# Will this change to a Trainium2 kernel pass its check?

The kernel runs 3 model parts in a row (bertl, olmo1, exaone) on the 8 cores of one Trainium2 chip. It is written with Tile and Bass and kept as a source tree under src/, which a build step joins into one file. The check builds it, runs it in the instruction-level simulator with the race detector on, and compares the outputs with a reference. The source before the change passes.

## The change

~~~diff
--- a/src/exaone/attention.py
+++ b/src/exaone/attention.py
@@ -39,11 +39,11 @@
     for b in range(B):
         for c in range(CHUNKS):
             nc.tensor.matmul(out[:, b * G : (b + 1) * G], t["e_v"][:, b, c, :], probs[c % 2][:, b, c // 2, :], start=False, stop=(b, c) == (B - 1, CHUNKS - 1))
-    rsum, mixT = cx.new("e_rsum"), cx.new("e_mixT")
+    rsum, mixT = cx.new("e_rsum"), t["e_mixT"]
     nc.vector.reciprocal(rsum[:], sums[:])
     for h in range(2):
         pick = lambda ap: ap.rearrange("e (b h l) -> e h l b", h=2, l=G // 2)[:, h]
-        nc.vector.tensor_tensor(mixT[h * E : (h + 1) * E], pick(out[:]), pick(rsum[:]), ALU.mult)
+        nc.vector.tensor_tensor(mixT[h * E : (h + 1) * E, :, :B], pick(out[:]), pick(rsum[:]), ALU.mult)
     yield
 def true_max(cx, banks, snew):
     nc, t = cx.nc, cx.t
--- a/src/exaone/config.py
+++ b/src/exaone/config.py
@@ -8,6 +8,7 @@
 CHUNKS = PAST // P
 HEADS = G + 1
 QKV = (G + 2) * E
+PAD = 32
 SPEC = {
     "exaone_w_q": (None, ALL), "exaone_w_k": (None, ALL), "exaone_w_v": (None, ALL), "exaone_w_o": (ALL, None),
     "exaone_k_past": (None, ALL, None, None), "exaone_v_past": (None, ALL, None, None),
--- a/src/exaone/ffn.py
+++ b/src/exaone/ffn.py
@@ -5,7 +5,7 @@
 from src.exaone.sums import partial, rms
 def gate(cx):
     nc, t = cx.nc, cx.t
-    act, hidT = cx.new("e_act"), cx.new("e_hidT")
+    act, hidT = cx.new("e_act"), t["e_hidT"][:, :, :B]
     banks = [cx.bank("l3", [P, KF, B]) for _ in range(2)]
     for n, bank in zip("gu", banks):
         w = t[f"e_w{n}"].rearrange("p k (m f) -> p k f m", f=KF)
@@ -13,11 +13,11 @@
             accumulate(cx, bank[:, f, :], [(w[:, k, f, :], t["e_x1T"][:, k, :]) for k in range(KD)])
         yield
     activation(cx, act[:], banks[0][:], ACT.Silu)
-    nc.vector.tensor_tensor(hidT[:], banks[1][:], act[:], ALU.mult)
+    nc.vector.tensor_tensor(hidT, banks[1][:], act[:], ALU.mult)
     yield
 def down(cx):
     t = cx.t
-    yield from partial(cx, 2, lambda at: [(t["e_hidT"][:, f, :], t["e_wdown"][:, f, at]) for f in range(KF)])
+    yield from partial(cx, 2, [(t["e_hidT"][:, f, :], t["e_wdown"][:, f, :]) for f in range(KF)])
 def finish(cx):
     nc, t = cx.nc, cx.t
     y = yield from rms(cx, 2, KD)
--- a/src/exaone/oproj.py
+++ b/src/exaone/oproj.py
@@ -2,7 +2,7 @@
 from src.exaone.config import G
 from src.exaone.sums import partial, rms
 def project(cx):
-    yield from partial(cx, 1, lambda at: [(cx.t["e_mixT"][:, l, :], cx.t["e_wo"][:, l, at]) for l in range(G // 2)])
+    yield from partial(cx, 1, [(cx.t["e_mixT"][:, l, :], cx.t["e_wo"][:, l, :]) for l in range(G // 2)])
 def norm(cx):
     nc, x1, x1T = cx.nc, cx.new("e_x1"), cx.new("e_x1T")
     y = yield from rms(cx, 1, 0)
--- a/src/exaone/plan.py
+++ b/src/exaone/plan.py
@@ -1,6 +1,6 @@
 from src.common.arena import bf, f32, ring
 from src.common.dims import P
-from src.exaone.config import B, CHUNKS, D, E, F, G, HEADS, KD, KF, QKV
+from src.exaone.config import B, CHUNKS, D, E, F, G, HEADS, KD, KF, PAD, QKV
 NVEC = 2 * KD
 def buffers():
     return [
@@ -50,15 +50,15 @@
         bf("e_pdiag", (B, G), *life, B),
         *ring(bf, "e_p", 2, (B, CHUNKS // 2, G), "gb1", "db"),
         f32("e_rsum", (B * G,), *life, E),
-        bf("e_mixT", (G // 2, B), *life),
-        bf("e_part", (D,), "gb2", "tail", B),
+        bf("e_mixT", (G // 2, PAD), *life),
+        bf("e_part", (D // 4,), "gb2", "tail"),
         bf("e_sqT", (KD, B), *life),
         f32("e_rstd", (2, B), *life),
         f32("e_y", (KD, B), "gb3", "tail"),
         f32("e_x1", (KD, B), "gb3", "tail"),
         bf("e_x1T", (KD, B), *life),
         bf("e_act", (KF, B), *life),
-        bf("e_hidT", (KF, B), *life),
+        bf("e_hidT", (KF, PAD), *life),
         bf("e_out", (D,), "db", "tail", B),
     ]
 def sum_in(cx, i):
--- a/src/exaone/qkv.py
+++ b/src/exaone/qkv.py
@@ -6,6 +6,8 @@
 def run(cx):
     nc, t = cx.nc, cx.t
     xT = cx.new("e_xT")
+    for n in ("e_mixT", "e_hidT"):
+        nc.gpsimd.memset(cx.new(n)[:], 0.0)
     nc.vector.tensor_copy(xT[:], summed(cx, 0))
     yield
     bank = cx.bank("l3", [B, QKV])
--- a/src/exaone/sums.py
+++ b/src/exaone/sums.py
@@ -3,20 +3,26 @@
 from src.common.dims import ALU, P
 from src.common.matmul import accumulate
 from src.common.norms import inverse_root
-from src.exaone.config import B, D, EPS, KD
+from src.exaone.config import B, D, EPS, KD, PAD
 from src.exaone.plan import sum_in
-def partial(cx, i, pairs_of):
+QUARTER = D // 4
+def partial(cx, i, pairs):
     nc, every = cx.nc, sum_in(cx, i)
-    part = every[:B, :] if i == 2 else cx.new("e_part")[:]
-    for n in range(4):
-        at = slice(n * 512, (n + 1) * 512)
-        bank = cx.bank("l3", [B, 512])
-        accumulate(cx, bank[:], pairs_of(at))
-        (nc.vector.tensor_copy, nc.scalar.copy)[n % 2](part[:, at], bank[:])
+    bank = cx.bank("l3", [P, QUARTER])
+    quads = [(slice(PAD * q, PAD * q + B), slice(QUARTER * q, QUARTER * (q + 1))) for q in range(4)]
+    for k, (lhsT, rhs) in enumerate(pairs):
+        for q, (_, at) in enumerate(quads):
+            out = bank[PAD * q : PAD * (q + 1), :]
+            cx.last_pe = nc.tensor.matmul(out, lhsT, rhs[:, at], start=k == 0, stop=k == len(pairs) - 1)
     if i == 2:
-        home.send(cx, lambda r: every[r * B : (r + 1) * B, :], part, every)
+        for q, (rows, at) in enumerate(quads):
+            (nc.vector.tensor_copy, nc.scalar.copy)[q % 2](every[:B, at], bank[rows, :])
+        home.send(cx, lambda r: every[r * B : (r + 1) * B, :], every[:B, :], every)
     else:
-        cx.ex.gather(every, part, "R b n -> S (R b) n")
+        part = cx.new("e_part")
+        nc.scalar.copy(part[:], bank[:])
+        for rows, at in quads:
+            cx.ex.gather(every[:, at], part[rows, :], "R b n -> S (R b) n")
     yield
 def summed(cx, i):
     bank = cx.bank("l3", [P, KD, B])
--- a/src/schedule.py
+++ b/src/schedule.py
@@ -130,10 +130,10 @@
     cx.enter("ga")
     o_load.down_weights(cx, 1)
     e_load.past(cx, "k")
-    lead(g0, 5)
+    lead(g0, 8)
     n1 = o_norm.run(cx, 1)
     lead(n1, 5)
-    lead(g0, 3)
+    lead(g0, 2)
     drain(n1)
     o_ffn.residual(cx, 1)
     e_load.vectors(cx)
~~~

## Review

The diff packs four quarter matmuls into one PSUM bank and pads e_mixT and e_hidT. This look opens src/exaone/sums.py to find how partial stands before the change, and which helpers set sends there.

~~~text
$ cat -n src/exaone/sums.py | sed -n '1,60p'
1	from src.common import home
2	from src.common.consts import fold_rhs
3	from src.common.dims import ALU, P
4	from src.common.matmul import accumulate
5	from src.common.norms import inverse_root
6	from src.exaone.config import B, D, EPS, KD
7	from src.exaone.plan import sum_in
8	def partial(cx, i, pairs_of):
9	    nc, every = cx.nc, sum_in(cx, i)
10	    part = every[:B, :] if i == 2 else cx.new("e_part")[:]
11	    for n in range(4):
12	        at = slice(n * 512, (n + 1) * 512)
13	        bank = cx.bank("l3", [B, 512])
14	        accumulate(cx, bank[:], pairs_of(at))
15	        (nc.vector.tensor_copy, nc.scalar.copy)[n % 2](part[:, at], bank[:])
16	    if i == 2:
17	        home.send(cx, lambda r: every[r * B : (r + 1) * B, :], part, every)
18	    else:
19	        cx.ex.gather(every, part, "R b n -> S (R b) n")
20	    yield
21	def summed(cx, i):
22	    bank = cx.bank("l3", [P, KD, B])
23	    view = sum_in(cx, i).rearrange("q (p k) -> q k p", k=KD)
24	    for k in range(KD):
25	        cx.nc.tensor.matmul(bank[:, k, :], view[:, k, :], fold_rhs(cx), start=True, stop=True)
26	    return bank
27	def rms(cx, i, gain):
28	    nc, t = cx.nc, cx.t
29	    y, sq, rstd = (cx.new(f"e_{n}") for n in ("y", "sqT", "rstd"))
30	    nc.scalar.copy(y[:], summed(cx, i))
31	    nc.vector.tensor_tensor(sq[:], y[:], y[:], ALU.mult)
32	    yield
33	    ms = cx.bank("l3", [P, B])
34	    accumulate(cx, ms[:], [(t["ones"][:], sq[:, k, :]) for k in range(KD)])
35	    nc.vector.tensor_scalar(rstd[:, 0], ms[:], 1.0 / D, EPS, ALU.mult, ALU.add)
36	    inverse_root(cx, rstd[:, 1], rstd[:, 0])
37	    nc.vector.tensor_tensor(y[:], y[:], rstd[:, 1].unsqueeze(1).to_broadcast([P, KD, B]), ALU.mult)
38	    nc.vector.tensor_tensor(y[:], y[:], t["e_vec"][:, gain : gain + KD].unsqueeze(2).to_broadcast([P, KD, B]), ALU.mult)
39	    return y
~~~

Those lines show partial calling cx.bank four times, with one group for each call, then a gather for i not 2 and home.send for i 2. This look asks where plan.py places e_part, e_mixT, e_hidT and their phases, and what sum_in returns.

~~~text
$ cat -n src/exaone/plan.py | sed -n '1,80p'
1	from src.common.arena import bf, f32, ring
2	from src.common.dims import P
3	from src.exaone.config import B, CHUNKS, D, E, F, G, HEADS, KD, KF, QKV
4	NVEC = 2 * KD
5	def buffers():
6	    return [
7	        bf("e_wqkv", (KD, QKV), "gb0", "gb1"),
8	        bf("e_k", (B, CHUNKS, E), "ga", "da"),
9	        bf("e_kT", (B, CHUNKS // 2, P), "ga", "gb2"),
10	        bf("e_v", (B, CHUNKS, E), "gb1", "gb3"),
11	        bf("e_wo", (G // 2, D), "gb2", "db"),
12	        bf("e_wg", (KD, KF * P), "gb3", "db"),
13	        bf("e_wu", (KD, KF * P), "db", "db"),
14	        bf("e_wdown", (KF, D), "db", "tail"),
15	        *tables(),
16	        *small(),
17	    ]
18	def tables():
19	    return [
20	        bf("e_vec16", (NVEC,), "ga", "ga"),
21	        f32("e_vec", (NVEC,), "ga", "tail"),
22	        *[bf(f"e_{n}16", (E,), "ga", "ga", B) for n in ("gq", "gk")],
23	        *[bf(f"e_{n}16", (E // 2,), "ga", "ga", B) for n in ("cos", "sin")],
24	        *[f32(f"e_rope{n}", (HEADS, 2, E // 2), "ga", "gb3", B) for n in "ab"],
25	        bf("e_delta", (B, G), "ga", "gb3", B),
26	        bf("e_sel", (B,), "ga", "gb3", B * G),
27	        bf("e_pick", (G,), "ga", "gb3", B * G),
28	        f32("e_ident32", (P,), "ga", "tail"),
29	    ]
30	def small():
31	    life = ("gb0", "tail")
32	    return [
33	        bf("e_xT", (KD, B), *life),
34	        f32("e_qkv", (QKV,), *life, B),
35	        f32("e_sq", (HEADS, E), "gb0", "gb2", B),
36	        f32("e_ms", (3, HEADS), *life, B),
37	        f32("e_rot", (HEADS, E), "gb0", "gb2", B),
38	        f32("e_qk", (HEADS, E), *life, B),
39	        bf("e_q2", (G, 2, E), "gb0", "gb2", B),
40	        bf("e_qT", (G, B), *life),
41	        bf("e_vnew", (E,), *life, B),
42	        f32("e_dot", (G, E), "gb1", "db", B),
43	        f32("e_snew", (4, G), *life, B),
44	        *ring(f32, "e_max", 2, (B * G,), *life),
45	        bf("e_max16", (B * G,), *life),
46	        f32("e_maxcol", (1,), *life, B * G),
47	        bf("e_maxdiag", (G,), *life, B * G),
48	        bf("e_negm", (G,), *life, B),
49	        bf("e_negdiag", (B, G), *life, B),
50	        bf("e_pdiag", (B, G), *life, B),
51	        *ring(bf, "e_p", 2, (B, CHUNKS // 2, G), "gb1", "db"),
52	        f32("e_rsum", (B * G,), *life, E),
53	        bf("e_mixT", (G // 2, B), *life),
54	        bf("e_part", (D,), "gb2", "tail", B),
55	        bf("e_sqT", (KD, B), *life),
56	        f32("e_rstd", (2, B), *life),
57	        f32("e_y", (KD, B), "gb3", "tail"),
58	        f32("e_x1", (KD, B), "gb3", "tail"),
59	        bf("e_x1T", (KD, B), *life),
60	        bf("e_act", (KF, B), *life),
61	        bf("e_hidT", (KF, B), *life),
62	        bf("e_out", (D,), "db", "tail", B),
63	    ]
64	def sum_in(cx, i):
65	    return cx.t["in_n" if i == 1 else "in_d"][:]
~~~

Which files lie below src, so that the arena, the exchange, the bank helper and the schedule can be opened?

~~~text
$ wc -l src/*
    1 src/NAME
   39 src/bertl/attention.py
   17 src/bertl/config.py
   37 src/bertl/ffn.py
   31 src/bertl/finish.py
   37 src/bertl/load.py
   40 src/bertl/oproj.py
   48 src/bertl/plan.py
   24 src/bertl/qkv.py
  206 src/build.py
   10 src/common/act.py
   83 src/common/arena.py
   40 src/common/consts.py
   25 src/common/context.py
   11 src/common/dims.py
   19 src/common/exchange.py
   13 src/common/home.py
    4 src/common/inbox.py
   21 src/common/matmul.py
   30 src/common/norms.py
   18 src/common/order.py
   16 src/common/pipe.py
   14 src/common/softmax.py
   32 src/common/stream.py
   68 src/exaone/attention.py
   15 src/exaone/config.py
   33 src/exaone/ffn.py
   12 src/exaone/keys.py
   52 src/exaone/load.py
   11 src/exaone/oproj.py
   65 src/exaone/plan.py
   38 src/exaone/qkv.py
   39 src/exaone/sums.py
    8 src/main.py
   45 src/olmo1/attention.py
   22 src/olmo1/config.py
   64 src/olmo1/entry.py
   41 src/olmo1/ffn.py
   25 src/olmo1/finish.py
   57 src/olmo1/load.py
   34 src/olmo1/norm.py
   64 src/olmo1/plan.py
  191 src/schedule.py
 1700 total
~~~

Lines 53 to 62 of plan.py give e_mixT and e_hidT the phases gb0 to tail, and e_part gb2 to tail on B partitions; sum_in returns in_n or in_d. The list shows 43 files. How does arena.py place these, and what does new allocate?

~~~text
$ cat -n src/common/arena.py | sed -n '1,80p'
1	from dataclasses import dataclass
2	from src.common.dims import BF16, F32, P
3	SBUF_BYTES = 212480
4	BANK_BYTES = 2048
5	ALIGN = 64
6	POWERS = (0.25, 0.5, 0.75, 1, 1.25, 1.5, 2, 3)
7	@dataclass
8	class Buf:
9	    name: str
10	    free: tuple
11	    dtype: object
12	    first: str
13	    last: str
14	    parts: int = P
15	    offset: int = -1
16	    @property
17	    def nbytes(self):
18	        n = 4 if self.dtype == F32 else 2
19	        for d in self.free:
20	            n *= d
21	        return -(-n // ALIGN) * ALIGN
22	def pack(bufs, stages):
23	    at = {s: i for i, s in enumerate(stages)}
24	    life = lambda b: at[b.last] - at[b.first] + 1
25	    tries = [fit(sorted(bufs, key=lambda b: -(b.nbytes**p) * life(b) ** q), at) for p in POWERS for q in (0, *POWERS)]
26	    top, offsets = min(tries, key=lambda x: x[0])
27	    for b in bufs:
28	        b.offset = offsets[b.name]
29	    return top
30	def fit(order, at):
31	    placed, offsets = [], {}
32	    for b in order:
33	        lo, hi = at[b.first], at[b.last]
34	        assert lo <= hi, b.name
35	        pos = 0
36	        for start, end in sorted((s, e) for s, e, first, last in placed if first <= hi and lo <= last):
37	            if pos + b.nbytes <= start:
38	                break
39	            pos = max(pos, end)
40	        offsets[b.name] = pos
41	        placed.append((pos, pos + b.nbytes, lo, hi))
42	    return max(end for _, end, _, _ in placed), offsets
43	class Arena:
44	    def __init__(self, tc, stack, bufs, stages, rings):
45	        self.plan = {b.name: b for b in bufs}
46	        assert len(self.plan) == len(bufs), "two buffers of one name"
47	        used = pack(bufs, stages)
48	        assert used <= SBUF_BYTES, f"the plan needs {used} bytes a partition"
49	        self.sbuf = stack.enter_context(tc.sbuf_pool(name="arena", bufs=1))
50	        self.psum = stack.enter_context(tc.psum_pool(name="banks", bufs=1))
51	        self.rings, self.turn, self.count = rings, dict.fromkeys(rings, 0), 0
52	        self.stages, self.stage = stages, 0
53	    def enter(self, stage):
54	        assert self.stages.index(stage) >= self.stage, stage
55	        self.stage = self.stages.index(stage)
56	    def alive(self, name):
57	        b = self.plan[name]
58	        assert self.stages.index(b.first) <= self.stage <= self.stages.index(b.last), (name, self.stages[self.stage])
59	        return b
60	    def new(self, name):
61	        b = self.alive(name)
62	        return self.sbuf.tile([b.parts, *b.free], b.dtype, offset=b.offset, name=name)
63	    def slot(self, name):
64	        turn = self.turn.setdefault(name, 0)
65	        self.turn[name] += 1
66	        count = sum(n.rpartition(".")[0] == name for n in self.plan)
67	        return self.new(f"{name}.{turn % count}")
68	    def bank(self, role, shape, dtype=F32):
69	        ring = self.rings[role]
70	        at = ring[self.turn[role] % len(ring)]
71	        self.turn[role] += 1
72	        self.count += 1
73	        size = 4 if dtype == F32 else 2
74	        for d in shape[1:]:
75	            size *= d
76	        assert size <= BANK_BYTES, shape
77	        return self.psum.tile(shape, dtype, offset=at * BANK_BYTES, name=f"{role}{self.count}")
78	def ring(make, name, slots, *rest):
79	    return [make(f"{name}.{i}", *rest) for i in range(slots)]
80	def bf(name, free, first, last, parts=P):
~~~

In arena.py, pack tries orders by byte size and stage count, fit places buffers so that those with overlapping stages share no bytes, Arena.__init__ asserts at most 212480 bytes a partition, and bank rotates a per-role ring of PSUM offsets, 2048 bytes at most. The hazards are memory, wider life and bank reuse. What are B, D, G and KF in config.py?

~~~text
$ cat -n src/exaone/config.py | sed -n '1,15p'
1	from src.common.dims import ALL, CORES, P
2	B, D, F = 16, 2048, 4096
3	PAST, E, G = 1024, 64, 4
4	SCALE = 0.125
5	EPS = 1e-6
6	KD = D // P
7	KF = F // CORES // P
8	CHUNKS = PAST // P
9	HEADS = G + 1
10	QKV = (G + 2) * E
11	SPEC = {
12	    "exaone_w_q": (None, ALL), "exaone_w_k": (None, ALL), "exaone_w_v": (None, ALL), "exaone_w_o": (ALL, None),
13	    "exaone_k_past": (None, ALL, None, None), "exaone_v_past": (None, ALL, None, None),
14	    "exaone_w_gate": (None, ALL), "exaone_w_up": (None, ALL), "exaone_w_down": (ALL, None),
15	}
~~~

B is 16, D 2048, G 4, KF 4, so e_mixT grows from 64 to 128 bytes, e_hidT from 128 to 256, and e_part falls from 4096 to 1024. What order does schedule.py give g0 and n1?

~~~text
$ cat -n src/schedule.py | sed -n '60,139p'
60	    b_load.vectors(cx, "qvec", vector)
61	    drain(qkv0)
62	    cx.enter("q1")
63	    o_load.qkv_weights(cx)
64	    weave(b_attention.run(cx, 0), b_qkv.run(cx, 1))
65	    cx.enter("a1")
66	    drain(b_attention.run(cx, 1))
67	    b_load.vectors(cx, "fvec", scalar)
68	    drain(b_oproj.project(cx, 0))
69	    norm0, project1, norm1 = b_oproj.finish(cx, 0), b_oproj.project(cx, 1), b_oproj.finish(cx, 1)
70	    lead(norm0, 1)
71	    drain(o_load.turn_tables(cx))
72	    cx.enter("u0")
73	    lead(project1, 1)
74	    drain(norm0, project1)
75	    lead(norm1, 1)
76	    fold = o_load.fold_qkv_weights(cx)
77	    drain(norm1)
78	    scalar(cx.new("o_vec")[:], cx.t["o_vec16"][:])
79	    lead(fold, 4)
80	    up0 = b_ffn.up(cx, 0)
81	    for _ in range(4):
82	        lead(up0, 1)
83	        lead(fold, 1)
84	    lead(up0, 1)
85	    o_load.gate_weights(cx, 0)
86	    drain(up0, fold)
87	    cx.enter("d0")
88	    drain(b_ffn.down(cx, 0, ("dve", "act")))
89	    cx.enter("u1")
90	    up1 = b_ffn.up(cx, 1)
91	    lead(up1, 1)
92	    drain(b_oproj.residual(cx, 0), b_oproj.residual(cx, 1), up1)
93	    act.want(cx, act.EXP)
94	def second_layer(cx):
95	    f0, n0 = b_finish.run(cx, 0), o_entry.norm(cx, 0)
96	    cx.enter("d1")
97	    d1 = b_ffn.down(cx, 1, ("act", "act"))
98	    for stage in (f0, d1, f0, n0, d1, n0, d1):
99	        lead(stage, 1)
100	    cx.enter("qa")
101	    qkv0 = o_entry.qkv(cx, 0)
102	    lead(qkv0, 1)
103	    o_load.o_weights(cx)
104	    o_load.gate_weights(cx, 1)
105	    drain(qkv0)
106	    cx.enter("qb")
107	    f1, n1 = b_finish.run(cx, 1), o_entry.norm(cx, 1)
108	    lead(f1, 2)
109	    lead(n1, 1)
110	    a0 = o_attention.run(cx, (0,))
111	    lead(a0, 1)
112	    drain(n1, a0)
113	    qkv1, norm0 = o_entry.qkv(cx, 1), o_norm.run(cx, 0)
114	    lead(qkv1, 4)
115	    o_load.gate_weights(cx, 2)
116	    o_load.gate_weights(cx, 3)
117	    lead(qkv1, 2)
118	    lead(norm0, 5)
119	    lead(qkv1, 3)
120	    o_ffn.residual(cx, 0)
121	    drain(norm0, qkv1)
122	    cx.enter("ab")
123	    o_load.down_weights(cx, 0)
124	    a123, g0 = o_attention.run(cx, (1, 2, 3)), o_ffn.gate(cx, 0, ["ab", "ga", "ga", "ga"])
125	    lead(a123, 7)
126	    for _ in range(3):
127	        lead(g0, 1)
128	        lead(a123, 1)
129	    lead(g0, 1)
130	    cx.enter("ga")
131	    o_load.down_weights(cx, 1)
132	    e_load.past(cx, "k")
133	    lead(g0, 5)
134	    n1 = o_norm.run(cx, 1)
135	    lead(n1, 5)
136	    lead(g0, 3)
137	    drain(n1)
138	    o_ffn.residual(cx, 1)
139	    e_load.vectors(cx)
~~~

Lines 124 to 136 show g0 is olmo1's gate generator: the change runs it 8 then 2 instead of 5 then 3, so the olmo1 order also moves. What follows line 136, and where is g0 drained?

~~~text
$ cat -n src/schedule.py | sed -n '139,191p'
139	    e_load.vectors(cx)
140	    e_load.tables(cx)
141	    e_load.constants(cx)
142	    drain(g0)
143	def both_last(cx):
144	    cx.enter("da")
145	    d0, keys = o_ffn.down(cx, 0), e_keys.turn(cx)
146	    lead(d0, 2)
147	    weave(keys, d0)
148	    cx.enter("gb0")
149	    e_load.qkv_weights(cx)
150	    weave(second_group(cx), third_layer(cx))
151	    o_finish.store(cx, 3)
152	def second_group(cx):
153	    slots = ["gb0", "gb1", "gb2", "gb3"]
154	    gate = o_ffn.gate(cx, 1, slots)
155	    for s in range(4):
156	        for _ in range(4):
157	            next(gate)
158	            yield
159	        loads = {0: [lambda: e_load.past(cx, "v")], 1: [lambda: e_load.o_weights(cx)], 2: [lambda: e_load.gate_weights(cx, "gate")]}
160	        cx.enter((slots + ["db"])[s + 1])
161	        for load in loads.get(s, []):
162	            load()
163	        if s == 1:
164	            yield from o_finish.run(cx, 0)
165	        if s < 2:
166	            b_finish.output(cx, s)
167	    drain(gate)
168	    e_load.gate_weights(cx, "up")
169	    e_load.down_weights(cx)
170	    for s in range(2):
171	        b_finish.store(cx, s)
172	    o_finish.store(cx, 0)
173	    for j in (1, 2, 3):
174	        yield from o_ffn.down(cx, j)
175	        if j > 1:
176	            yield from o_finish.run(cx, j - 1)
177	            o_finish.store(cx, j - 1)
178	    cx.enter("tail")
179	    yield from o_finish.run(cx, 3)
180	def third_layer(cx):
181	    yield from wait(5)
182	    for stage in (e_qkv.run, e_attention.run, e_oproj.project):
183	        yield from stage(cx)
184	    yield from wait(2)
185	    for stage in (e_oproj.norm, e_ffn.gate, e_ffn.down):
186	        yield from stage(cx)
187	    yield from wait(3)
188	    yield from e_ffn.finish(cx)
189	def wait(pieces):
190	    for _ in range(pieces):
191	        yield
~~~

second_group and third_layer are woven; gb0 is entered before both, and qkv.run follows five waits. Line 142 drains g0. How does the exchange gather issue its send, receive and semaphore steps now that it is called four times?

~~~text
$ cat -n src/common/exchange.py | sed -n '1,19p'
1	from contextlib import contextmanager
2	from src.common.dims import GROUP
3	class Exchange:
4	    def __init__(self, cc):
5	        self.cc, self.free = cc, list(cc.sems)
6	    def _send(self, out, in_, **how):
7	        sem = self.free.pop(0)
8	        inc = self.cc.remote_dma_broadcast_einops(out, in_, remote_sem=sem, **how)
9	        self.cc.wait_inc(sem, inc, acquire=[out])
10	    def gather(self, out, in_, pattern):
11	        self._send(out, in_, repeat=pattern)
12	    def scatter(self, out, in_, pattern):
13	        self._send(out, in_, rearrange=pattern)
14	@contextmanager
15	def opened(cx, inboxes, drams, sems):
16	    outs = [cx.new(n)[:] for n in inboxes] + drams
17	    with cx.tc.collective(replica_groups=GROUP, shared_outs=outs, sems=sems) as cc:
18	        cx.ex = Exchange(cc)
19	        yield
~~~

Each gather pops one semaphore from free and names it in a wait_inc that acquires out, so project would pop four where it popped one. A hazard is running out of semaphores. Where are sems counted, and what does schedule.py set up?

~~~text
$ cat -n src/schedule.py | sed -n '1,60p'
1	from contextlib import ExitStack
2	from src.bertl import attention as b_attention
3	from src.bertl import ffn as b_ffn
4	from src.bertl import finish as b_finish
5	from src.bertl import load as b_load
6	from src.bertl import oproj as b_oproj
7	from src.bertl import plan as b_plan
8	from src.bertl import qkv as b_qkv
9	from src.common import act, consts, exchange, inbox
10	from src.common.context import Ctx
11	from src.common.dims import BF16, CORES, ENG
12	from src.common.matmul import warm
13	from src.common.order import drain, lead, weave
14	from src.exaone import attention as e_attention
15	from src.exaone import ffn as e_ffn
16	from src.exaone import keys as e_keys
17	from src.exaone import load as e_load
18	from src.exaone import oproj as e_oproj
19	from src.exaone import plan as e_plan
20	from src.exaone import qkv as e_qkv
21	from src.olmo1 import attention as o_attention
22	from src.olmo1 import entry as o_entry
23	from src.olmo1 import ffn as o_ffn
24	from src.olmo1 import finish as o_finish
25	from src.olmo1 import load as o_load
26	from src.olmo1 import norm as o_norm
27	from src.olmo1 import plan as o_plan
28	STAGES = ["start", "q0", "q1", "a1", "u0", "d0", "u1", "d1", "qa", "qb", "ab", "ga", "da", "gb0", "gb1", "gb2", "gb3", "db", "tail"]
29	RINGS = {"mm": [0, 1, 2], "up": [0, 1, 2, 5], "ln": [3, 4], "pv": [5], "sc": [3, 4], "tp": [6, 7], "l3": [5, 6, 7]}
30	IN_ORDER = {ENG.PE, ENG.Activation, ENG.DVE, ENG.Pool, ENG.SP}
31	def plan():
32	    return inbox.plan("start", "tail") + consts.plan("start", "tail") + b_plan.buffers() + o_plan.buffers() + e_plan.buffers()
33	def run(tc, ins, outs):
34	    with ExitStack() as stack:
35	        cx = Ctx(tc, ins, outs, stack, plan(), STAGES, RINGS)
36	        cx.y0 = [tc.nc.dram_tensor(f"y0_{s}", [CORES, 48, 1024], BF16) for s in range(2)]
37	        cx.y1 = tc.nc.dram_tensor("y1_0", [CORES, 16, 2048], BF16)
38	        drams = [d[:, :, :] for d in [*cx.y0, cx.y1]]
39	        stack.enter_context(exchange.opened(cx, inbox.SIZES, drams, 80))
40	        stack.enter_context(tc.manual_schedule(engines=IN_ORDER))
41	        first_layer(cx)
42	        second_layer(cx)
43	        both_last(cx)
44	def first_layer(cx):
45	    scalar, vector = cx.nc.scalar.copy, cx.nc.vector.tensor_copy
46	    act.want(cx, act.EXP)
47	    warm(cx, 7)
48	    consts.build(cx)
49	    b_load.first(cx)
50	    cx.core = cx.nc.gpsimd.partition_id()
51	    b_load.residuals(cx, 0)
52	    b_load.residuals(cx, 1)
53	    consts.build_mine(cx)
54	    o_load.constants(cx)
55	    cx.enter("q0")
56	    o_load.tables(cx)
57	    o_load.vectors(cx)
58	    qkv0 = b_qkv.run(cx, 0)
59	    lead(qkv0, 3)
60	    b_load.vectors(cx, "qvec", vector)
~~~

Line 39 gives 80 semaphores and RINGS at 29 lets up and l3 share bank 5 and ln and sc share 3 and 4. Do olmo1/ffn.py gate steps hold banks across yields that the reordered n1 could overwrite?

~~~text
$ cat -n src/olmo1/ffn.py | sed -n '1,41p'
1	from src.common.act import SILU, activation, want
2	from src.common.dims import ACT, ALU, OWN, P
3	from src.olmo1.config import GROUPS, KD, KF, SLICES, own
4	from src.olmo1.entry import by_sender, gathered
5	from src.olmo1.plan import hidden_in, hidden_tiles, part_in
6	def gate(cx, g, slots):
7	    nc, t = cx.nc, cx.t
8	    cx.enter(slots[0])
9	    cx.new(f"o_hid.{g}")
10	    width = len(GROUPS[g]) * P
11	    per = KF // SLICES
12	    for f in range(KF):
13	        s, c = divmod(f, per)
14	        cx.enter(slots[s])
15	        act, hid = cx.arena.slot("o_act"), t[f"o_hid.{g}"]
16	        silu = lambda bank: activation(cx, act[:, :width], bank[:], ACT.Silu)
17	        product = lambda bank: nc.vector.tensor_tensor(by_sender(hid[:, f, :]), gathered(bank), gathered(act[:, :width]), ALU.mult)
18	        want(cx, SILU)
19	        for n, engine, evacuate, results in (("g", "act", silu, [act]), ("u", "dve", product, [act, hid])):
20	            w = t[f"o_w{n}.{s}"]
21	            pairs = [(w[:, k, c * P : (c + 1) * P], hidden_in(cx, g, k)) for k in range(KD)]
22	            cx.pipe.run(f"gate_{n}", engine, cx.bank("mm", [P, width]), pairs, evacuate, [w, *hidden_tiles(cx, g)], results)
23	            yield
24	def down(cx, j):
25	    t = cx.t
26	    g = 0 if j in GROUPS[0] else 1
27	    at = slice((j - GROUPS[g][0]) * P, (j - GROUPS[g][0] + 1) * P)
28	    for n in range(4):
29	        cols = slice(n * 512, (n + 1) * 512)
30	        weights = [t[f"o_wdown.{f * 2 // KF}"][:, f % (KF // 2), cols] for f in range(KF)]
31	        pairs = [(t[f"o_hid.{g}"][:, f, at], w) for f, w in enumerate(weights)]
32	        pairs.append((t["mine"][: own(g), j - GROUPS[g][0], :], t[f"o_x16.{g}"][:, cols]))
33	        used = [t[f"o_hid.{g}"], t["o_wdown.0"], t["o_wdown.1"], t["mine"], t[f"o_x16.{g}"]]
34	        part = cx.arena.slot("o_sum")
35	        cx.pipe.copy("down", ("dve", "act")[n % 2], cx.bank("mm", [P, 512]), pairs, part[:], used, part)
36	        if j == 0:
37	            cx.ex.gather(cx.t["in_d"][:, cols], part[:OWN, :], "R i n -> S (R i) n")
38	        cx.ex.scatter(part_in(cx, j)[:, cols], part[:], "R (S i) n -> S (R i) n")
39	        yield
40	def residual(cx, g):
41	    cx.nc.scalar.copy(cx.new(f"o_x16.{g}")[:], cx.t[f"o_x1.{g}"][:])
~~~

Each gate step runs pipe.run on an mm bank with one yield, so a step holds its bank to evacuation; each of the four steps of down, at 24 to 39, pops one semaphore for a scatter and, for j of 0, one more for a gather. Does pipe.py evacuate at once, or leave work behind a yield?

~~~text
$ cat -n src/common/pipe.py | sed -n '1,16p'
1	from src.common.matmul import accumulate
2	class Pipe:
3	    def __init__(self, cx):
4	        self.cx, alloc, nc = cx, cx.tc.alloc_semaphore, cx.nc
5	        self.engines = {e: (q, alloc(f"pipe_pe_{e}"), alloc(f"pipe_{e}")) for e, q in (("act", nc.scalar), ("dve", nc.vector))}
6	    def run(self, name, engine, bank, pairs, evacuate, operands, results, **how):
7	        queue, pe, copied = self.engines[engine]
8	        done = {(pe, 1): [t[:] for t in operands], (copied, 1): [t[:] for t in (bank, *results)]}
9	        with self.cx.tc.tile_critical(name=name, done=done) as section:
10	            accumulate(self.cx, bank[:], pairs, **how).then_inc(pe, 1)
11	            queue.wait_ge(pe, 1)
12	            evacuate(bank).then_inc(copied, 1)
13	        self.cx.last_pe = section
14	    def copy(self, name, engine, bank, pairs, out, operands, result):
15	        copy = self.cx.nc.scalar.copy if engine == "act" else self.cx.nc.vector.tensor_copy
16	        self.run(name, engine, bank, pairs, lambda b: copy(out, b[:]), operands, [result])
~~~

pipe.run puts the accumulate and the evacuation in one tile_critical section and sets cx.last_pe, so no bank is left over at a gate yield. Four groups that start in one PSUM bank at partitions 0, 32, 64 and 96 remain open: what do docs/ say of start and pending groups?

~~~text
$ grep -rnE 'start=|start flag|column tile|col tile|tile_size|row tile|has_written|accumulat.*(bank|group|partition)|(32|quadrant).*partition|sends? (open|outstanding|in flight)' docs
(library or docs, not printed)
~~~

On TRN2, says docs/trainium-docs/memories/02-psum.md, start=True resets has_written bits, not data, over one whole bank in just those 32-partition quadrants that the matmul writes, and groups in different quadrants of a bank do not affect each other, so the four interleaved groups look sound. Packing waste, the exact semaphore total and source partitions above 0 in a gather stay open.

## Verdict

1. The change gives partial one l3 bank with four column groups, pads e_mixT and e_hidT, splits one gather into four, and moves olmo1's g0 steps.
2. PSUM: four turns become one; the l3 ring has three entries, so later turns keep their banks. By 02-psum.md, on TRN2 a start resets has_written bits, not data, in the quadrants its matmul writes; each of the four groups here has a quadrant of its own.
3. Pads: the memset fills both tiles in qkv.run, after gb0 is entered (schedule.py 148); plan.py lines 53 and 61 keep them to tail.
4. in_n: summed reads all columns, so each of the four acquires precedes it.
5. g0: 4 + 8 + 2 of 16 steps, the rest drained at line 142; pipe.run leaves no bank open at a yield.
6. Semaphores: three more pops against 80; the total is open.
7. Memory, the heaviest risk: e_mixT and e_hidT add 64 + 128 = 192 bytes from gb0; e_part falls by 3072 from gb2. The limit is 212480, and packing waste is open.
8. Gather source partitions 32 to 96 and the Scalar copy across quadrants are open too, likely legal. Likely outcome: passes.

Forecast: passes.

## The check

~~~text
tile_stack_bertl_olmo1_exaone.py: 41 modules, 1545 lines
Relative error of output 0 in the simulator: 4.131e-03
Relative error of output 1 in the simulator: 7.456e-03
Relative error of output 2 in the simulator: 1.074e-02
1 passed
~~~

## What the pass rests on

The check passed, with output 2 at relative error 1.074e-02. The pads that widen lhsT to 32 columns rest on the memset in qkv.run. Which lines of exaone/qkv.py allocate and fill e_mixT and e_hidT now, and on which engine?

~~~text
$ cat -n src/exaone/qkv.py | sed -n '1,40p'
1	from src.common.dims import ALU, AX, BF16, P
2	from src.common.matmul import accumulate
3	from src.common.norms import inverse_root
4	from src.exaone.config import B, E, EPS, G, HEADS, KD, QKV
5	from src.exaone.sums import summed
6	def run(cx):
7	    nc, t = cx.nc, cx.t
8	    xT = cx.new("e_xT")
9	    for n in ("e_mixT", "e_hidT"):
10	        nc.gpsimd.memset(cx.new(n)[:], 0.0)
11	    nc.vector.tensor_copy(xT[:], summed(cx, 0))
12	    yield
13	    bank = cx.bank("l3", [B, QKV])
14	    accumulate(cx, bank[:], [(xT[:, k, :], t["e_wqkv"][:, k, :]) for k in range(KD)])
15	    qkv, sq, ms, rot, qk = (cx.new(f"e_{n}") for n in ("qkv", "sq", "ms", "rot", "qk"))
16	    nc.vector.tensor_copy(qkv[:], bank[:])
17	    vnew = cx.new("e_vnew")
18	    nc.scalar.copy(vnew[:], bank[:, HEADS * E :])
19	    heads = qkv[:, : HEADS * E].rearrange("b (h e) -> b h e", e=E)
20	    nc.vector.tensor_tensor(sq[:], heads, heads, ALU.mult)
21	    nc.vector.tensor_reduce(ms[:, 0], sq[:], AX.X, ALU.add)
22	    nc.vector.tensor_scalar(ms[:, 1], ms[:, 0], 1.0 / E, EPS, ALU.mult, ALU.add)
23	    inverse_root(cx, ms[:, 2], ms[:, 1])
24	    nc.vector.tensor_tensor(sq[:], heads, ms[:, 2].unsqueeze(2).to_broadcast([B, HEADS, E]), ALU.mult)
25	    halves = sq.rearrange("b h (i e) -> b h i e", i=2)
26	    turned = rot.rearrange("b h (i e) -> b h i e", i=2)
27	    for i in range(2):
28	        nc.vector.tensor_tensor(turned[:, :, i], halves[:, :, 1 - i], t["e_ropeb"][:, :, i], ALU.mult)
29	    nc.vector.tensor_tensor(qk.rearrange("b h (i e) -> b h i e", i=2), halves, t["e_ropea"][:], ALU.mult)
30	    nc.vector.tensor_tensor(qk[:], qk[:], rot[:], ALU.add)
31	    q2, qT = cx.new("e_q2"), cx.new("e_qT")
32	    for i in range(2):
33	        nc.vector.tensor_copy(q2[:, :, i], qk[:, :G])
34	    yield
35	    yield
36	    bank = cx.bank("l3", [P, G, B], dtype=BF16)
37	    for g in range(G):
38	        nc.tensor.transpose(bank[:, g, :], q2[:, g].rearrange("b i e -> b (i e)"), t["ident"][:B, :B])
39	    nc.vector.tensor_copy(qT[:], bank[:])
40	    yield
~~~

Lines 9 and 10 of qkv.py allocate both tiles and zero all of each on gpsimd; attention.py and ffn.py write the first B of 32 columns. Does a matmul over the 16 unfilled pad columns fail the check when the memset narrows to those B columns?

The memset at qkv.py line 10 guards the pads: partial reads 32 columns of e_mixT and e_hidT per matmul, but attention and gate write the first 16. Narrowed to those 16 columns, it leaves columns 16 to 31 holding bytes of whatever lay there in the arena before. The first project matmul then reads bytes not written through e_mixT, likely a bad read in the simulator. The pad rows of the PSUM bank go to no gather, so wrong values are not what should show first.

~~~diff
--- a/src/exaone/qkv.py
+++ b/src/exaone/qkv.py
@@ -7,7 +7,7 @@
     nc, t = cx.nc, cx.t
     xT = cx.new("e_xT")
     for n in ("e_mixT", "e_hidT"):
-        nc.gpsimd.memset(cx.new(n)[:], 0.0)
+        nc.gpsimd.memset(cx.new(n)[:, :, :B], 0.0)
     nc.vector.tensor_copy(xT[:], summed(cx, 0))
     yield
     bank = cx.bank("l3", [B, QKV])
~~~

Bad read: the build likely accepts it, and the simulator should stop at a matmul reading e_mixT in partial, in sums.py, with a message of uninitialized or potentially conflicting bytes.

~~~text
tile_stack_bertl_olmo1_exaone.py: 41 modules, 1545 lines
E   concourse.bass_interp.WorkerFailure: Worker process crashed during simulation: 1 (exit code 1), 2 (exit code 1), 3 (exit code 1), 4 (exit code 1), 5 (exit code 1), 6 (exit code 1), 7 (exit code 1), 8 (exit code 1)
E   Worker 1 raised RuntimeError: Attempt to read data for sbuf tensor e_mixT_2814 (id: 296) accessed memory that's potentially conflicting with
E     - o_hid.0_1800 (debug: Some(OpDebugInfo(OpDebugInfoData { op_name: None, tensorizer_id: None, filename: Some("tile_stack_bertl_olmo1_exaone.py"), lineno: Some(77), bass_funcname: Some("common_arena__Arena.new"), kernel_name: Some("test_tile_stack_bertl_olmo1_exaone:timed_kernel"), 
E    [len(self.mem_ids) = 354]
E   caused by RuntimeError: in instruction I-8766: OpDebugInfo(OpDebugInfoData { op_name: None, tensorizer_id: None, filename: Some("tile_stack_bertl_olmo1_exaone.py"), lineno: Some(802), bass_funcname: Some("exaone_sums__partial"), kernel_name: Some("test_tile_stack_bertl_olmo1_exaone:timed_kernel"), 
E   (The other workers' errors are in this exception's `raised`, and on stderr.)
1 failed
~~~

## Why

In the changed src/exaone/qkv.py, run allocates e_mixT and e_hidT and zeroes all 32 columns of each on gpsimd; attention.py and ffn.py then write the first 16, and partial in src/exaone/sums.py feeds all 32 to its matmuls. That version passed. With the memset narrowed to the first 16 columns, the run failed in exaone_sums__partial: a read of e_mixT met bytes potentially conflicting with o_hid.0, an olmo1 tile. That bears out the memset for e_mixT; the run stopped there, so e_hidT is not isolated. Nor do the runs isolate the shared l3 bank, the four gathers, the semaphore count or the moved g0 steps. In these runs, the kernel held where every e_mixT column that partial's matmuls read had been written through that tile, and failed where the pad columns had not.

Read before the verdict: src/exaone/sums.py:1-60, src/exaone/plan.py:1-80, src/common/arena.py:1-80, src/exaone/config.py:1-15, src/schedule.py:60-139, src/schedule.py:139-191, src/common/exchange.py:1-19, src/schedule.py:1-60, src/olmo1/ffn.py:1-41, src/common/pipe.py:1-16.
